# Will this change to a Trainium2 kernel pass its check?

The kernel runs 3 model parts in a row (unet, mamba780, pythia1b) on the 8 cores of one Trainium2 chip. It is written with Tile and Bass and kept as a source tree under src/, which a build step joins into one file. The check builds it, runs it in the instruction-level simulator with the race detector on, and compares the outputs with a reference. The source before the change passes.

## The change

~~~diff
--- a/src/mamba/mix.py
+++ b/src/mamba/mix.py
@@ -1,5 +1,5 @@
 from concourse import mybir
-from src.mamba.config import POS, SEG
+from src.mamba.config import POS, SEG, VAL
 from src.mamba.plan import G_O
 ALU = mybir.AluOpType
 TURN, SUM = (2, 3), (6, 7, 2)
@@ -36,7 +36,10 @@
     s.act.hold(V, gated[m])
     n = s.dve.up(V.tensor_tensor(out=y[:, m, :], in0=y2[:, m, :], in1=sg[:, m, :], op=ALU.mult))
     s.dve.hold(A, n)
+    if m < VAL - 1:
+        s.act.up(A.activation(out=y2[:, m, :], in_=y[:, m, :], func=mybir.ActivationFunctionType.Square))
+    else:
+        s.dve.chain(V)
+        s.dve.up(V.tensor_tensor(out=y2[:, m, :], in0=y[:, m, :], in1=y[:, m, :], op=ALU.mult))
     s.act.up(A.activation(out=yg[:, m, :], in_=y[:, m, :], func=mybir.ActivationFunctionType.Copy, scale=col[:, G_O + m : G_O + m + 1]))
-    s.dve.chain(V)
-    s.dve.up(V.tensor_tensor(out=y2[:, m, :], in0=y[:, m, :], in1=y[:, m, :], op=ALU.mult))
 
--- a/src/mamba/project.py
+++ b/src/mamba/project.py
@@ -47,10 +47,9 @@
             s.act.hold(T, spent[-1])
             for i, out in enumerate((b0[:, 0:POS], b1[:, 0:256], b1[:, 256:384])):
                 ins = T.matmul(out, lhsT=uc[:, PUT, 128 * i : 128 * i + 128], rhs=uc[:, GET, 128 * i : POS], start=True, stop=True)
-            s.pe.hold(V, s.pe.up(ins))
-            s.dve.up(V.tensor_copy(out=link[:, 0:384], in_=b0[:, 0:384]))
-            s.dve.up(V.tensor_copy(out=link[:, 384:768], in_=b1[:, 0:384]))
-            s.dve.chain(V)
+            s.pe.hold(A, s.pe.up(ins))
+            s.act.up(A.copy(out=link[:, 0:384], in_=b0[:, 0:384]))
+            s.act.hold(V, s.act.up(A.copy(out=link[:, 384:768], in_=b1[:, 0:384])))
         def fades(m):
             for head in (2 * m, 2 * m + 1):
                 faded[head] = s.dve.up(V.tensor_tensor(out=fade[:, head, :], in0=fade[:, head, :], in1=link[:, :], op=ALU.mult))
@@ -68,9 +67,9 @@
         ready = decay.rows(k, s, ready)
         convolve(GET)
         for m in range(VAL):
+            spread(m)
             matmuls(wu, 128 * m)
             convolve(m)
-            spread(m)
         s.pe.done(wu)
         preload(k, SILU)
         soften(PUT)
@@ -102,5 +101,6 @@
         s.pe.owns(a["ma.wdt"], a["ones"], a["upto"], a["eye"], a["sel"], a["mask"], a["ident"])
         s.act.owns(col)
         s.dve.owns(a["ma.na"], a["ma.per"], a["ma.rs"], a["ma.skip"], R, x, link, col)
+        s.act.owns(link)
         s.all_own(acc, uc, sg, fade, *(a["ma." + n] for n in ("dt", "dta", "d3", "nrun", "R3", "run", "lo", "vd", "y", "y2", "yg")), *a.bank)
 
--- a/src/pythia/layer.py
+++ b/src/pythia/layer.py
@@ -13,5 +13,5 @@
     gather(k.tc, (a["py.all"][:, :, :], a["py.part"][:, :, :].rearrange("p n b -> p (n b)"), "R p n -> S p R n", None))
 def store(k, outs):
     finish.run(k)
-    k.nc.sync.dma_start(out=outs[2][:, :], in_=k.arena["py.rowsout"][:, :])
+    k.nc.scalar.dma_start(out=outs[2][:, :], in_=k.arena["py.rowsout"][:, :])
 
--- a/src/pythia/setup.py
+++ b/src/pythia/setup.py
@@ -1,5 +1,6 @@
 from concourse import mybir
 from src.common import columns
+from src.common.warm import busy
 from src.pythia.config import PART, SCALE
 from src.pythia.plan import ROWS, at
 ALU = mybir.AluOpType
@@ -40,6 +41,7 @@
                     at = 128 * (4 * t + b)
                     ins = T.transpose(out=half[:, at : at + 128], in_=raw[:, 4 * (g - 3 * part) + b, 128 * t : 128 * t + 128], identity=a["ident"][:, :])
             s.pe.hold(e, s.pe.up(ins))
+            busy(k, s, 3, 5)
             src = half[:, :].rearrange("p (t b s) -> p t b s", t=PART, b=4)
             line.up((A.copy if even else V.tensor_copy)(out=keys[:, :, 4 * g : 4 * g + 4, :], in_=src))
         s.pe.owns(raw, a["ident"])
--- a/src/schedule.py
+++ b/src/schedule.py
@@ -51,7 +51,7 @@
     unet.conv2(k)
     pythia_setup.turn_keys(k, 0)
     unet_setup.cut(k)
-    warm(k, "warm3", 6)
+    warm(k, "warm3", 2)
     gate(a["un.H0b1"])
     mamba_load.inputs(k, ins)
     mamba_load.outputs(k, ins)
@@ -60,7 +60,7 @@
     warm(k, "warm4", 6)
     unet.finish(k)
     gate(a["un.mixallc"])
-    pythia_load.attention(k, ins, ("w_v", "w_o"))
+    pythia_load.attention(k, ins, ("w_v",))
     mamba_setup.vectors(k, 7)
     pythia_setup.vectors(k, 7)
     warm(k, "warm5", 12)
@@ -68,6 +68,7 @@
     pythia_load.attention(k, ins, ("w_q", "w_k"))
     pythia_load.cache(k, ins)
     pythia_load.up(k, ins)
+    pythia_load.attention(k, ins, ("w_o",))
     mamba.enter(k)
     unet.store(k, outs)
     mamba.body(k)
--- a/src/unet/load.py
+++ b/src/unet/load.py
@@ -30,7 +30,7 @@
 def attention(k, ins):
     for n in "kqv":
         w = k.arena["un.w" + n]
-        k.stream.load("un.w" + n, [(w, w[:, :, :], ins["unet_w_" + n][:, :].rearrange("(p t) n -> p t n", t=ROW))])
+        k.stream.load("un.w" + n, [(w, w[:, :, :], ins["unet_w_" + n][:, :].rearrange("(p t) n -> p t n", t=ROW)[:, :, bass.ds(k.pid % 2 * 128, STEP)])])
 def output(k, ins):
     a, st = k.arena, k.stream
     rows = ins["unet_w_o"][:, :].rearrange("(g r) n -> r g n", r=GROUP)
--- a/src/unet/plan.py
+++ b/src/unet/plan.py
@@ -1,5 +1,5 @@
 from src.common.arena import BF16, F32
-from src.unet.config import GROUP, HALF, POS, ROW, SIDE, TAPS
+from src.unet.config import HALF, POS, ROW, SIDE, STEP, TAPS
 def place(a):
     a.pack(
         "vec", 0,
@@ -13,7 +13,7 @@
     end = a.pack(
         "u", 0,
         ("un.w1", [128, TAPS, ROW, 160], BF16), ("un.w2", [128, TAPS, ROW, 160], BF16),
-        *((f"un.w{n}", [128, ROW, GROUP], BF16) for n in "kqv"), ("un.w3", [128, ROW, 128], BF16),
+        *((f"un.w{n}", [128, ROW, STEP], BF16) for n in "kqv"), ("un.w3", [128, ROW, 128], BF16),
         ("un.wo", [128, 8, 160], BF16), ("un.wo3", [64, 4, 160], BF16),
         ("un.x", [128, 4, 160], BF16), ("un.y", [128, 4, 160], BF16), ("un.x1", [128, 4, 160], BF16),
         *((f"un.{n}", [128, w], F32) for n, w in (("cbb1", 160), ("cbb2", 160), ("bob", 160), ("bvb", 192))),
--- a/src/unet/setup.py
+++ b/src/unet/setup.py
@@ -1,5 +1,5 @@
 import concourse.bass as bass
-from src.unet.config import EOF_SCALE, SIDE, STEP
+from src.unet.config import EOF_SCALE, SIDE
 def pads(k):
     nc, a = k.nc, k.arena
     with k.sections.open("un.pads") as s:
@@ -35,7 +35,7 @@
         s.all_own(a.bank[bank])
 def cut(k):
     nc, a = k.nc, k.arena
-    V, two, third = nc.vector, bass.ds(k.vpid % 2 * STEP, 128), slice(128, 192)
+    V, two, third = nc.vector, bass.ds(k.vpid % 2 * 64, 128), bass.ds((k.vpid + 1) % 2 * 128, 64)
     wk, wq, wv = (a["un.w" + n] for n in "kqv")
     with k.sections.open("un.cut") as s:
         up = s.dve.up
~~~

## Review

The change touches mix.py, project.py, layer.py, pythia/setup.py, schedule.py, unet/load.py, unet/plan.py and unet/setup.py. Which source files exist under src, so that each of the touched orders can be followed to where it is set?

~~~text
$ wc -l src/*
    1 src/NAME
  206 src/build.py
   43 src/common/arena.py
    9 src/common/columns.py
   61 src/common/consts.py
   14 src/common/exchange.py
   14 src/common/kit.py
   17 src/common/norm.py
   50 src/common/order.py
   28 src/common/stream.py
    4 src/common/tables.py
    9 src/common/warm.py
   16 src/main.py
   12 src/mamba/config.py
   75 src/mamba/decay.py
   26 src/mamba/layer.py
   29 src/mamba/load.py
   41 src/mamba/mix.py
   27 src/mamba/plan.py
   76 src/mamba/prep.py
  105 src/mamba/project.py
   35 src/mamba/rows.py
   30 src/mamba/setup.py
   57 src/mamba/tail.py
   63 src/pythia/attend.py
    9 src/pythia/config.py
   28 src/pythia/finish.py
   16 src/pythia/layer.py
   27 src/pythia/load.py
   45 src/pythia/mlp.py
   56 src/pythia/norm.py
   32 src/pythia/plan.py
   40 src/pythia/qkv.py
   48 src/pythia/setup.py
   86 src/schedule.py
   99 src/unet/attend.py
   12 src/unet/config.py
   42 src/unet/conv.py
   32 src/unet/layer.py
   39 src/unet/load.py
   67 src/unet/norm.py
   26 src/unet/out.py
   41 src/unet/plan.py
   42 src/unet/qkv.py
   47 src/unet/setup.py
 1882 total
~~~

The listing showed 44 Python files, with the order helpers in src/common/order.py (50 lines). What do up, hold, chain, owns, done and all_own in that file do to semaphores and tile ownership?

~~~text
$ cat -n src/common/order.py | sed -n '1,50p'
1	from contextlib import contextmanager
2	SETS = 6
3	LINES = ("pe", "act", "dve", "pool", "aux")
4	def views(tensors):
5	    return [t[:] for t in {t.name: t for t in tensors}.values()]
6	class Count:
7	    def __init__(self, tc, name):
8	        self.sem, self.n, self.tensors, self.early = tc.alloc_semaphore(name), 0, [], {}
9	    def up(self, ins, by=1):
10	        ins.then_inc(self.sem, by)
11	        self.n += by
12	        return self.n
13	    def hold(self, engine, n=None):
14	        n = self.n if n is None else n
15	        if n > 0:
16	            engine.wait_ge(self.sem, n)
17	    def owns(self, *tensors):
18	        self.tensors += tensors
19	    def done(self, *tensors):
20	        self.early.setdefault(self.n, []).extend(tensors)
21	    def chain(self, engine):
22	        self.hold(engine)
23	class Section:
24	    def __init__(self, counts):
25	        for c in counts:
26	            c.n, c.tensors, c.early = 0, [], {}
27	        self.pe, self.act, self.dve, self.pool, self.aux = counts
28	        self.rows, self.values, self.sums = [], [], []
29	    def all_own(self, *tensors):
30	        for c in (self.pe, self.act, self.dve, self.pool, self.aux):
31	            if c.n:
32	                c.owns(*tensors)
33	class Sections:
34	    def __init__(self, tc):
35	        self.tc, self.turn = tc, 0
36	        self.sets = [[Count(tc, f"{line}{i}") for line in LINES] for i in range(SETS)]
37	    @contextmanager
38	    def open(self, name):
39	        counts = self.sets[self.turn % SETS]
40	        self.turn += 1
41	        done, s, nc = {}, Section(counts), self.tc.nc
42	        with self.tc.tile_critical(name=name, done=done):
43	            yield s
44	            for c, engine in zip(counts, (nc.tensor, nc.scalar, nc.vector, nc.gpsimd)):
45	                if c.n in c.early and c.tensors:
46	                    c.hold(engine)
47	                    c.up(engine.nop())
48	            for c in counts:
49	                for n, tensors in sorted({**c.early, **({c.n: c.early.get(c.n, []) + c.tensors} if c.n else {})}.items()):
50	                    done[(c.sem, n)] = views(tensors)
~~~

The listing showed src/mamba/project.py with 105 lines, where spread moves ahead of the matmuls and its copies change engine. Which waits do spread, fades, convolve and matmuls hold before the change?

~~~text
$ cat -n src/mamba/project.py | sed -n '1,80p'
1	from concourse import mybir
2	from src.common.tables import EXP, SILU, SOFTPLUS, preload
3	from src.common.warm import busy
4	from src.mamba import decay, mix, plan
5	from src.mamba.config import GET, IN, POS, PUT, VAL
6	ALU = mybir.AluOpType
7	ACT = mybir.ActivationFunctionType
8	PROJ = (0, 1)
9	def run(k):
10	    nc, a = k.nc, k.arena
11	    T, A, V, col = nc.tensor, nc.scalar, nc.vector, a["ma.col"]
12	    h, wu, wz, R, x, acc, uc, sg, link, fade = (a["ma." + n] for n in ("h", "wu", "wz", "R", "x", "acc", "uc", "sg", "link", "fade"))
13	    with k.sections.open("ma.project") as s:
14	        banks, freed, mixed, soft, spent = [], [], {}, {}, []
15	        def matmuls(w, at):
16	            n = len(banks)
17	            bank = a.bank[PROJ[n % 2]]
18	            if n >= 2:
19	                s.dve.hold(T, freed[n - 2])
20	            for c in range(IN):
21	                ins = T.matmul(bank[:, 0:POS], lhsT=w[:, c, at : at + 128], rhs=h[:, c, :], start=c == 0, stop=c == IN - 1)
22	            banks.append((bank[:, 0:POS], s.pe.up(ins)))
23	        def scale(out):
24	            bank, n = banks[len(freed)]
25	            s.pe.hold(V, n)
26	            freed.append(s.dve.up(V.tensor_tensor(out=out, in0=bank, in1=R[:, :], op=ALU.mult)))
27	        def convolve(m):
28	            u, out, tap = x[:, len(mixed) % 2, :], acc[:, m, :], lambda j: col[:, plan.tap(m, j) : plan.tap(m, j) + 1]
29	            if len(mixed) >= 2:
30	                s.dve.hold(V, list(mixed.values())[-2])
31	            scale(u)
32	            s.dve.chain(V)
33	            s.dve.up(V.tensor_scalar(out=out, in0=u, scalar1=tap(3), scalar2=None, op0=ALU.mult))
34	            for back in (1, 2, 3):
35	                s.dve.chain(V)
36	                mixed[m] = s.dve.up(V.scalar_tensor_tensor(out=out[:, back:], in0=u[:, 0 : POS - back], scalar=tap(3 - back), in1=out[:, back:], op0=ALU.mult, op1=ALU.add))
37	        def soften(m):
38	            s.dve.hold(A, mixed[m])
39	            soft[m] = s.act.up(A.activation(out=uc[:, m, :], in_=acc[:, m, :], func=ACT.Silu))
40	        def gates(m):
41	            scale(sg[:, m, :])
42	            s.dve.hold(A)
43	            gated[m] = s.act.up(A.activation(out=sg[:, m, :], in_=sg[:, m, :], func=ACT.Silu))
44	        def links():
45	            s.act.hold(T, soft[GET])
46	            b0, b1 = a.bank[4], a.bank[5]
47	            s.act.hold(T, spent[-1])
48	            for i, out in enumerate((b0[:, 0:POS], b1[:, 0:256], b1[:, 256:384])):
49	                ins = T.matmul(out, lhsT=uc[:, PUT, 128 * i : 128 * i + 128], rhs=uc[:, GET, 128 * i : POS], start=True, stop=True)
50	            s.pe.hold(V, s.pe.up(ins))
51	            s.dve.up(V.tensor_copy(out=link[:, 0:384], in_=b0[:, 0:384]))
52	            s.dve.up(V.tensor_copy(out=link[:, 384:768], in_=b1[:, 0:384]))
53	            s.dve.chain(V)
54	        def fades(m):
55	            for head in (2 * m, 2 * m + 1):
56	                faded[head] = s.dve.up(V.tensor_tensor(out=fade[:, head, :], in0=fade[:, head, :], in1=link[:, :], op=ALU.mult))
57	        def spread(m):
58	            for head in (2 * m, 2 * m + 1):
59	                decay.spread(k, s, head, ready, spent)
60	        gated, faded = {}, {}
61	        preload(k, SOFTPLUS)
62	        ready = decay.steps(k, s)
63	        preload(k, EXP)
64	        matmuls(wu, 128 * PUT)
65	        ready = decay.sums(k, s, ready)
66	        convolve(PUT)
67	        matmuls(wu, 128 * GET)
68	        ready = decay.rows(k, s, ready)
69	        convolve(GET)
70	        for m in range(VAL):
71	            matmuls(wu, 128 * m)
72	            convolve(m)
73	            spread(m)
74	        s.pe.done(wu)
75	        preload(k, SILU)
76	        soften(PUT)
77	        soften(GET)
78	        soften(0)
79	        matmuls(wz, 0)
80	        gates(0)
~~~

The two files answered: Count.chain holds an engine on its own line's latest count, and project.py lines 70 to 73 issue matmuls, convolve, spread. The hazards so far are link readers, banks 4 and 5, and the PROJ bank order. What follows line 80 and what owns link?

~~~text
$ cat -n src/mamba/project.py | sed -n '78,105p'
78	        soften(0)
79	        matmuls(wz, 0)
80	        gates(0)
81	        matmuls(wz, 128)
82	        links()
83	        fades(0)
84	        mix.turn(k, s, 0, soft)
85	        gates(1)
86	        soften(1)
87	        mix.heads(k, s, 0, faded)
88	        matmuls(wz, 256)
89	        s.pe.done(wz, h)
90	        fades(1)
91	        mix.turn(k, s, 1, soft)
92	        mix.gate(k, s, 0, gated)
93	        soften(2)
94	        mix.heads(k, s, 1, faded)
95	        gates(2)
96	        fades(2)
97	        mix.turn(k, s, 2, soft)
98	        mix.gate(k, s, 1, gated)
99	        mix.heads(k, s, 2, faded)
100	        busy(k, s, 6, PROJ[0])
101	        mix.gate(k, s, 2, gated)
102	        s.pe.owns(a["ma.wdt"], a["ones"], a["upto"], a["eye"], a["sel"], a["mask"], a["ident"])
103	        s.act.owns(col)
104	        s.dve.owns(a["ma.na"], a["ma.per"], a["ma.rs"], a["ma.skip"], R, x, link, col)
105	        s.all_own(acc, uc, sg, fade, *(a["ma." + n] for n in ("dt", "dta", "d3", "nrun", "R3", "run", "lo", "vd", "y", "y2", "yg")), *a.bank)
~~~

Lines 78 to 105 showed that link is owned by the dve line and links runs at line 82 between the gate matmuls and fades(0). Which banks and waits does decay.spread use, now that it precedes matmuls and convolve?

~~~text
$ cat -n src/mamba/decay.py | sed -n '1,75p'
1	from concourse import mybir
2	from src.mamba.config import IN, POS, SEG
3	ALU = mybir.AluOpType
4	ACT = mybir.ActivationFunctionType
5	DT, COL, ROW = 2, 3, 2
6	PAIRS = ((4, 5), (6, 7))
7	def steps(k, s):
8	    nc, a = k.nc, k.arena
9	    T, V, h, w, dt, dta = nc.tensor, nc.vector, a["ma.h"], a["ma.wdt"], a["ma.dt"], a["ma.dta"]
10	    bank, flat = a.bank[DT], dt[:, :, :].rearrange("p i h -> p (i h)")
11	    for i in range(3):
12	        acc = bank[:, 6 * i : 6 * i + 6]
13	        for c in range(IN):
14	            ins = T.matmul(acc, lhsT=h[:, c, 128 * i : 128 * i + 128], rhs=w[:, c, :], start=c == 0, stop=c == IN - 1)
15	    s.pe.hold(V, s.pe.up(ins))
16	    for i in range(3):
17	        s.dve.up(V.scalar_tensor_tensor(out=dt[:, i, :], in0=bank[:, 6 * i : 6 * i + 6], scalar=a["ma.rs"][:, i : i + 1], in1=a["ma.per"][:, 12:18], op0=ALU.mult, op1=ALU.add))
18	    s.dve.hold(nc.scalar)
19	    s.act.hold(V, s.act.up(nc.scalar.activation(out=flat, in_=flat, func=ACT.Softplus)))
20	    rate, d3 = a["ma.na"][:, :].unsqueeze(1).to_broadcast([128, 3, 6]), a["ma.d3"]
21	    s.dve.up(V.tensor_tensor(out=dta[:, :, :], in0=dt[:, :, :], in1=rate, op=ALU.mult))
22	    s.dve.chain(V)
23	    for term in range(3):
24	        ready = s.dve.up(V.tensor_copy(out=d3[:, :, 6 * term : 6 * term + 6], in_=dta[:, :, :]))
25	        s.dve.chain(V)
26	        if term < 2:
27	            s.dve.up(V.tensor_tensor(out=dta[:, :, :], in0=dta[:, :, :], in1=d3[:, :, 6 * term : 6 * term + 6], op=ALU.subtract))
28	            s.dve.chain(V)
29	    return ready
30	def sums(k, s, ready):
31	    nc, a = k.nc, k.arena
32	    T, V, d3, upto, nrun, col = nc.tensor, nc.vector, a["ma.d3"], a["upto"], a["ma.nrun"], a.bank[COL]
33	    s.dve.hold(T, ready)
34	    for i in range(3):
35	        for r in range(i + 1):
36	            for term in range(3):
37	                lhs = upto[:, :] if r == i else a["ones"][:, :]
38	                ins = T.matmul(col[:, 6 * i : 6 * i + 6], lhsT=lhs, rhs=d3[:, r, 6 * term : 6 * term + 6], start=r == 0 and term == 0, stop=r == i and term == 2)
39	    s.pe.hold(V, s.pe.up(ins))
40	    return s.dve.up(V.tensor_scalar_mul(nrun[:, :, :].rearrange("p i h -> p (i h)"), col[:, 0:18], -1.0))
41	def rows(k, s, ready):
42	    nc, a = k.nc, k.arena
43	    T, V, R3, row = nc.tensor, nc.vector, a["ma.R3"], a.bank[ROW]
44	    s.dve.hold(T, ready)
45	    for i in range(3):
46	        ins = T.transpose(out=row[0:6, 128 * i : 128 * i + 128], in_=a["ma.nrun"][:, i, :], identity=a["eye"][:, :])
47	    s.pe.hold(V, s.pe.up(ins))
48	    rest, lo, minus = a["ma.run"], a["ma.lo"], row[0:6, 0:POS]
49	    s.dve.up(V.tensor_scalar_mul(R3[0:6, :], minus, -1.0))
50	    s.dve.chain(V)
51	    s.dve.up(V.scalar_tensor_tensor(out=rest[:, :], in0=minus, scalar=-1.0, in1=R3[0:6, :], op0=ALU.mult, op1=ALU.subtract))
52	    s.dve.chain(V)
53	    s.dve.up(V.tensor_copy(out=lo[:, :], in_=rest[:, :]))
54	    s.dve.chain(V)
55	    s.dve.up(V.tensor_copy(out=R3[32:38, :], in_=lo[:, :]))
56	    return s.dve.up(V.tensor_tensor(out=R3[64:70, :], in0=rest[:, :], in1=lo[:, :], op=ALU.subtract))
57	def spread(k, s, h, ready, spent):
58	    nc, a = k.nc, k.arena
59	    T, A, R3, sel = nc.tensor, nc.scalar, a["ma.R3"], a["sel"]
60	    s.dve.hold(T, ready)
61	    if h >= 2:
62	        s.act.hold(T, spent[h - 2])
63	    banks = [a.bank[b] for b in PAIRS[h % 2]]
64	    marks = []
65	    for i in range(3):
66	        n, out = POS - 128 * i, banks[0][:, 0:POS] if i == 0 else banks[1][:, 256 * (i - 1) : 256 * (i - 1) + POS - 128 * i]
67	        T.matmul(out, lhsT=sel[:, h, :], rhs=R3[:, 128 * i : POS], start=True, stop=False)
68	        ins = T.matmul(out[:, 0:128], lhsT=a["ident"][:, :], rhs=a["mask"][:, :], start=False, stop=True)
69	        if i != 1:
70	            marks.append(s.pe.up(ins))
71	    for i in range(3):
72	        s.pe.hold(A, marks[min(i, 1)])
73	        src = banks[0][:, 0:POS] if i == 0 else banks[1][:, 256 * (i - 1) : 256 * (i - 1) + POS - 128 * i]
74	        n = s.act.up(A.activation(out=a["ma.fade"][:, h, SEG[i] : SEG[i + 1]], in_=src, func=ACT.Exp, bias=a["ma.nrun"][:, i, h : h + 1], scale=1.0))
75	    spent.append(n)
~~~

In decay.py lines 57 to 75 spread holds the tensor engine on ready and spent[h-2] and writes banks 4 to 7, so the moved spread needs no PROJ bank. In mix.py, what reads or overwrites y2 and y around the new Square, and behind which waits?

~~~text
$ cat -n src/mamba/mix.py | sed -n '1,41p'
1	from concourse import mybir
2	from src.mamba.config import POS, SEG
3	from src.mamba.plan import G_O
4	ALU = mybir.AluOpType
5	TURN, SUM = (2, 3), (6, 7, 2)
6	def turn(k, s, m, soft):
7	    nc, a = k.nc, k.arena
8	    T, V, uc, vd, dt, half = nc.tensor, nc.vector, a["ma.uc"], a["ma.vd"], a["ma.dt"], a.half(TURN[m % 2])
9	    s.act.hold(T, soft[m])
10	    if m == 2:
11	        s.dve.hold(T, s.values[0])
12	    for i in range(3):
13	        ins = T.transpose(out=half[:, 128 * i : 128 * i + 128], in_=uc[:, m, 128 * i : 128 * i + 128], identity=a["ident"][:, :])
14	    s.pe.hold(V, s.pe.up(ins))
15	    heads = lambda ap: ap.rearrange("p i (h e) -> p i h e", e=64)
16	    step = dt[:, :, 2 * m : 2 * m + 2].unsqueeze(3).to_broadcast([128, 3, 2, 64])
17	    src = half[:, 0:POS].rearrange("p (i c) -> p i c", i=3)
18	    s.values.append(s.dve.up(V.tensor_tensor(out=heads(vd[:, :, 128 * m : 128 * m + 128]), in0=heads(src), in1=step, op=ALU.mult)))
19	def heads(k, s, m, faded):
20	    a, T = k.arena, k.nc.tensor
21	    vd, fade = a["ma.vd"], a["ma.fade"]
22	    s.dve.hold(T, max(s.values[m], faded[2 * m + 1]))
23	    for b in (0, 1):
24	        head = 2 * m + b
25	        for i in range(3):
26	            out = a.bank[SUM[m]][64 * b : 64 * b + 64, 128 * i : POS]
27	            ins = T.matmul(out, lhsT=vd[:, i, 64 * head : 64 * head + 64], rhs=fade[:, head, SEG[i] : SEG[i + 1]], start=i == 0, stop=i == 2)
28	    s.sums.append(s.pe.up(ins))
29	def gate(k, s, m, gated):
30	    nc, a = k.nc, k.arena
31	    V, A = nc.vector, nc.scalar
32	    uc, sg, y, y2, yg, col = (a["ma." + n] for n in ("uc", "sg", "y", "y2", "yg", "col"))
33	    s.pe.hold(V, s.sums[m])
34	    s.dve.up(V.scalar_tensor_tensor(out=y2[:, m, :], in0=uc[:, m, :], scalar=a["ma.skip"][:, m : m + 1], in1=a.bank[SUM[m]][:, 0:POS], op0=ALU.mult, op1=ALU.add))
35	    s.dve.chain(V)
36	    s.act.hold(V, gated[m])
37	    n = s.dve.up(V.tensor_tensor(out=y[:, m, :], in0=y2[:, m, :], in1=sg[:, m, :], op=ALU.mult))
38	    s.dve.hold(A, n)
39	    s.act.up(A.activation(out=yg[:, m, :], in_=y[:, m, :], func=mybir.ActivationFunctionType.Copy, scale=col[:, G_O + m : G_O + m + 1]))
40	    s.dve.chain(V)
41	    s.dve.up(V.tensor_tensor(out=y2[:, m, :], in0=y[:, m, :], in1=y[:, m, :], op=ALU.mult))
~~~

mix.py lines 35 to 41 gave the y2 order. The kqv tiles of the unet memory plan shrink. Which tiles and sizes stand in src/unet/plan.py, and what follows the end of pack u?

~~~text
$ cat -n src/unet/plan.py | sed -n '1,41p'
1	from src.common.arena import BF16, F32
2	from src.unet.config import GROUP, HALF, POS, ROW, SIDE, TAPS
3	def place(a):
4	    a.pack(
5	        "vec", 0,
6	        ("un.g1", [80, 2], BF16), ("un.b1", [80, 2], BF16), ("un.g2", [80, 2], BF16), ("un.b2", [80, 2], BF16),
7	        ("un.g3", [80, 2], BF16), ("un.b3", [80, 2], BF16),
8	        ("un.bq", [128, 1], BF16), ("un.bk", [128, 1], BF16), ("un.b3kq", [128, 1], BF16), ("un.colf", [128, 3], F32),
9	        ("un.cb1", [2, 160], BF16), ("un.cb2", [1, 160], BF16), ("un.bo", [1, 160], BF16), ("un.bv", [1, 192], BF16),
10	        ("un.st", [80, 8, 6], F32), ("un.mv", [80, 2], F32), ("un.gm", [80, 2], F32), ("un.ga", [80, 2], F32), ("un.var", [80, 1], F32), ("un.A", [80, 2], F32), ("un.B", [80, 2], F32),
11	        ("un.sum", [128, 10], F32), ("un.nmax", [128, 10], F32),
12	    )
13	    end = a.pack(
14	        "u", 0,
15	        ("un.w1", [128, TAPS, ROW, 160], BF16), ("un.w2", [128, TAPS, ROW, 160], BF16),
16	        *((f"un.w{n}", [128, ROW, GROUP], BF16) for n in "kqv"), ("un.w3", [128, ROW, 128], BF16),
17	        ("un.wo", [128, 8, 160], BF16), ("un.wo3", [64, 4, 160], BF16),
18	        ("un.x", [128, 4, 160], BF16), ("un.y", [128, 4, 160], BF16), ("un.x1", [128, 4, 160], BF16),
19	        *((f"un.{n}", [128, w], F32) for n, w in (("cbb1", 160), ("cbb2", 160), ("bob", 160), ("bvb", 192))),
20	        *((f"un.hs{n}{h}{j}", [HALF, SIDE], BF16) for n in "01" for h in "ab" for j in "01"),
21	        *((f"un.H0{h}{j}", [128, ROW // 2, SIDE], BF16) for h in "ab" for j in "01"),
22	    )
23	    turned = end
24	    end = a.pack("u", end, *((f"un.H1{h}{j}", [128, ROW // 2, SIDE], BF16) for h in "ab" for j in "01"))
25	    a.pack("u", 9600, *((f"un.w{n}2", [128, ROW, w], BF16) for n, w in (("k", 128), ("q", 128), ("v", 192))))
26	    a.pack(
27	        "u", 0,
28	        ("un.mixalla", [128, 8, 256], BF16), ("un.mixallb", [128, 8, 128], BF16), ("un.mixallc", [128, 8, 128], BF16), *((f"un.y0s{i}", [128, 160], BF16) for i in range(4)),
29	    )
30	    a.pack(
31	        "u", turned,
32	        ("un.kT", [128, POS], BF16), ("un.qT", [128, POS], BF16), ("un.kq3", [128, POS], BF16), ("un.q3", [64, 256], BF16),
33	        ("un.v", [128, 4, 192], BF16), ("un.p", [128, 3, POS], BF16),
34	    )
35	    a.pack(
36	        "u", end,
37	        ("un.pT", [128, 3, POS], BF16), ("un.mix", [128, 4, 192], BF16),
38	        ("un.mixsa", [128, 256], BF16), ("un.mixsb", [128, 128], BF16), ("un.mixsc", [128, 128], BF16), ("un.mixs3", [64, 256], BF16),
39	        ("un.mixall3", [64, 4, POS], BF16),
40	    )
41	    a.pack("keep", 0, *((f"y0.{i}", [128, 1536], BF16) for i in range(4)))
~~~

plan.py line 25 pins un.wk2 to un.wv2 at byte 9600. Hazards now also include that fixed offset against the shifted un.w tiles. What are STEP, GROUP, ROW and TAPS, pid and vpid, and which imports stand in the unet files?

~~~text
$ grep -rnE '\bpid\b|vpid|STEP|GROUP|^ROW|ROW =|TAPS|SIDE =|HALF =|import .*bass|VAL\b.*=|SEG\b.*=' src
src/mamba/mix.py:27:            ins = T.matmul(out, lhsT=vd[:, i, 64 * head : 64 * head + 64], rhs=fade[:, head, SEG[i] : SEG[i + 1]], start=i == 0, stop=i == 2)
src/mamba/config.py:6:VAL = MINE // 128
src/mamba/config.py:8:TAPS = 4
src/mamba/config.py:11:SEG = (0, 384, 640, 768)
src/mamba/config.py:12:GROUP = CH // 8
src/mamba/layer.py:4:ROWS = "rows"
src/mamba/decay.py:5:DT, COL, ROW = 2, 3, 2
src/mamba/decay.py:74:        n = s.act.up(A.activation(out=a["ma.fade"][:, h, SEG[i] : SEG[i + 1]], in_=src, func=ACT.Exp, bias=a["ma.nrun"][:, i, h : h + 1], scale=1.0))
src/mamba/rows.py:1:import concourse.bass as bass
src/mamba/rows.py:3:from src.mamba.config import GROUP, VAL
src/mamba/rows.py:19:        freed.append(s.act.up(A.copy(out=part[:, 2 * n : 2 * n + 2, i, :], in_=bank[:, 0:384].rearrange("p (s c) -> p s c", c=GROUP))))
src/mamba/rows.py:24:def finish(k, pid):
src/mamba/rows.py:33:            s.pool.up(P.tensor_tensor(out=y1s[:, i, :], in0=total[:, i, :], in1=y0[:, bass.ds(pid * GROUP, GROUP)], op=ALU.add))
src/mamba/plan.py:3:ROWS = 35
src/mamba/load.py:1:import concourse.bass as bass
src/mamba/load.py:12:        todo.append((rows, rows[TAP + 3 * j : TAP + 3 * j + 3, :], cut(line[bass.ds(k.pid * MINE, MINE)])))
src/mamba/load.py:25:    st.group("ma.wu", [(u, u[:, :, MINE:], w[:, :, 3072:3328]), (u, u[:, :, 0:MINE], w[:, :, bass.ds(k.pid * MINE, MINE)])])
src/pythia/plan.py:4:ROWS = sum(n for _, n in VECTORS)
src/pythia/qkv.py:6:Q, K, VAL, ROPE = 0, 1, 2, (3, 4)
src/pythia/qkv.py:36:            s.dve.up(V.tensor_scalar(out=vn[:, n, :], in0=a.bank[VAL][:, B * n : B * n + B], scalar1=col[:, bias : bias + 1], scalar2=None, op0=ALU.add))
src/common/kit.py:12:        self.pid, self.apid = nc.sync.partition_id(), nc.scalar.partition_id()
src/common/kit.py:13:        self.vpid, self.ppid = nc.vector.partition_id(), nc.gpsimd.partition_id()
src/common/exchange.py:2:GROUPS = [list(range(8))]
src/common/exchange.py:5:    with tc.collective(replica_groups=GROUPS, shared_outs=[p[0] for p in parts], sems=len(parts), stream=stream) as cc:
src/common/exchange.py:11:    with tc.collective(replica_groups=GROUPS, shared_outs=[p[0] for p in parts], shared_ins=[p[1] for p in parts], sems=len(parts), stream=stream) as cc:
src/unet/config.py:3:ROW = 10
src/unet/config.py:4:TAPS = 3
src/unet/config.py:6:SIDE = POS // 2 + 2
src/unet/config.py:7:HALF = MINE // 2
src/unet/config.py:11:GROUP = 5 * HEAD
src/unet/config.py:12:STEP = 3 * HEAD
src/unet/setup.py:1:import concourse.bass as bass
src/unet/setup.py:2:from src.unet.config import EOF_SCALE, SIDE, STEP
src/unet/setup.py:22:ROWS = (("cb1", 2, "cbb1"), ("cb2", 1, "cbb2"), ("bo", 1, "bob"), ("bv", 1, "bvb"))
src/unet/setup.py:38:    V, two, third = nc.vector, bass.ds(k.vpid % 2 * STEP, 128), slice(128, 192)
src/unet/plan.py:2:from src.unet.config import GROUP, HALF, POS, ROW, SIDE, TAPS
src/unet/plan.py:15:        ("un.w1", [128, TAPS, ROW, 160], BF16), ("un.w2", [128, TAPS, ROW, 160], BF16),
src/unet/plan.py:16:        *((f"un.w{n}", [128, ROW, GROUP], BF16) for n in "kqv"), ("un.w3", [128, ROW, 128], BF16),
src/unet/conv.py:5:from src.unet.config import ROW, TAPS
src/unet/conv.py:25:                for j in range(TAPS):
(51 lines in all)
~~~

The grep gave STEP as 3 times HEAD and GROUP as 5 times HEAD, ROW 10, TAPS 3, and pid from nc.sync at kit.py line 12. src/mamba/plan.py has 27 lines. At which fixed or running offsets do the mamba weights and tiles lie, and do they share pack u with unet tiles?

~~~text
$ cat -n src/mamba/plan.py | sed -n '1,27p'
1	from src.common.arena import BF16, F32
2	from src.mamba.config import IN, MINE, POS, VAL
3	ROWS = 35
4	G_A, G_O, TAP = 0, 12, 15
5	def tap(m, j):
6	    return TAP + 3 * j + m if m < VAL else TAP + 12 + 2 * j + m - VAL
7	def weights(a):
8	    a.pack("w1", 0, ("ma.wu", [128, IN, MINE + 256], BF16), ("ma.wz", [128, IN, MINE], BF16), ("ma.h", [128, IN, POS], BF16))
9	    a.pack("w2", 0, ("ma.wdt", [128, IN, 6], BF16), ("ma.wo", [128, VAL, 1536], BF16))
10	    a.pack(
11	        "vec", 2560,
12	        ("ma.rows", [ROWS, 128], BF16), ("ma.col", [128, ROWS], F32), ("ma.head", [1, 18], BF16), ("ma.per", [128, 18], F32), ("ma.skip", [128, 3], F32), ("ma.na", [128, 6], F32),
13	    )
14	def place(a):
15	    at = a.pack("u", 32768, ("ma.junk", [128, 1280], BF16), ("ma.dg", [128, 3, 128], F32), ("ma.R", [128, POS], F32), ("ma.x", [128, 2, POS], F32))
16	    at = a.pack("u", at, ("ma.acc", [128, VAL + 2, POS], F32))
17	    at = a.pack("u", at, ("ma.uc", [128, VAL + 2, POS], BF16), ("ma.sg", [128, VAL, POS], BF16), ("ma.vd", [128, 3, MINE], BF16), ("ma.link", [128, 768], BF16))
18	    at = a.pack("u", at, ("ma.fade", [128, 6, 768], BF16), ("ma.y", [128, VAL, POS], BF16), ("ma.y2", [128, VAL, POS], BF16), ("ma.yg", [128, VAL, POS], BF16))
19	    a.pack(
20	        "u", at,
21	        ("ma.R3", [96, POS], BF16), ("ma.run", [6, POS], F32), ("ma.lo", [6, POS], BF16), ("ma.dtb", [128, 6], F32),
22	        ("ma.ss", [128, 3, 3], F32), ("ma.rs", [128, 3], F32), ("ma.dt", [128, 3, 6], F32), ("ma.dta", [128, 3, 6], F32), ("ma.d3", [128, 3, 18], BF16), ("ma.nrun", [128, 3, 6], F32),
23	        ("ma.res", [128, 12, 24], BF16), ("ma.mid", [128, 12, 24], F32), ("ma.tot", [128, 27], F32), ("xp", [128, 16, 24], BF16),
24	        ("ma.pay", [128, 342], BF16), ("ma.pays", [128, 8, 342], BF16),
25	    )
26	    a.pack("u", 32768, ("ma.part", [128, 8, 3, 192], BF16), ("ma.sum", [128, 3, 192], BF16), ("ma.y1s", [128, 3, 192], BF16))
27	    a.pack("u", 32768 + 2560 + 1536 + 1536 + 3072 + 7680, ("ma.y1", [128, 3, 1536], BF16))
~~~

Mamba tiles start at byte 32768 of zone u, and unet tiles above 19200 now shift by the shrunken kqv. The kqv cut indices now change. How does cut in src/unet/setup.py use two and third for wk, wq, wv and w3?

~~~text
$ cat -n src/unet/setup.py | sed -n '1,47p'
1	import concourse.bass as bass
2	from src.unet.config import EOF_SCALE, SIDE, STEP
3	def pads(k):
4	    nc, a = k.nc, k.arena
5	    with k.sections.open("un.pads") as s:
6	        for n in "01":
7	            for h, col in (("a", 0), ("b", SIDE - 1)):
8	                for j in "01":
9	                    hs = a[f"un.hs{n}{h}{j}"]
10	                    s.pool.up(nc.gpsimd.memset(hs[:, col : col + 1], 0.0))
11	                    s.pool.owns(hs)
12	def columns(k):
13	    nc, a = k.nc, k.arena
14	    col, kq = a["un.colf"], a["un.b3kq"]
15	    with k.sections.open("un.columns") as s:
16	        V = nc.vector
17	        s.dve.up(V.tensor_copy(out=col[:, 0:1], in_=a["un.bk"][:, :]))
18	        s.dve.up(V.tensor_scalar_mul(col[:, 1:2], a["un.bq"][:, :], EOF_SCALE))
19	        s.dve.up(V.tensor_copy(out=col[0:64, 2:3], in_=kq[0:64, :]))
20	        s.dve.up(V.tensor_scalar_mul(col[64:128, 2:3], kq[64:128, :], EOF_SCALE))
21	        s.dve.owns(col, kq, a["un.bk"], a["un.bq"])
22	ROWS = (("cb1", 2, "cbb1"), ("cb2", 1, "cbb2"), ("bo", 1, "bob"), ("bv", 1, "bvb"))
23	def spread(k, bank, first, last):
24	    nc, a = k.nc, k.arena
25	    with k.sections.open("un.spread") as s:
26	        for row, n, out in ROWS[first:last]:
27	            src, dst = a["un." + row], a["un." + out]
28	            s.dve.hold(nc.tensor)
29	            s.pe.up(nc.tensor.matmul(a.bank[bank][:, 0 : dst.shape[1]], lhsT=a["ones"][0:n, 0:128], rhs=src[0:n, :], start=True, stop=True))
30	            s.pe.hold(nc.vector)
31	            s.dve.up(nc.vector.tensor_copy(out=dst[:, :], in_=a.bank[bank][:, 0 : dst.shape[1]]))
32	            s.pe.owns(src)
33	            s.dve.owns(dst)
34	        s.pe.owns(a["ones"])
35	        s.all_own(a.bank[bank])
36	def cut(k):
37	    nc, a = k.nc, k.arena
38	    V, two, third = nc.vector, bass.ds(k.vpid % 2 * STEP, 128), slice(128, 192)
39	    wk, wq, wv = (a["un.w" + n] for n in "kqv")
40	    with k.sections.open("un.cut") as s:
41	        up = s.dve.up
42	        up(V.tensor_copy(out=a["un.w3"][:, :, 0:64], in_=wk[:, :, third]))
43	        up(V.tensor_copy(out=a["un.w3"][:, :, 64:128], in_=wq[:, :, third]))
44	        for w, n in ((wk, "k"), (wq, "q"), (wv, "v")):
45	            up(V.tensor_copy(out=a[f"un.w{n}2"][:, :, 0:128], in_=w[:, :, two]))
46	        up(V.tensor_copy(out=a["un.wv2"][:, :, 128:192], in_=wv[:, :, third]))
47	        s.dve.owns(wk, wq, wv, *(a["un." + n] for n in ("w3", "wk2", "wq2", "wv2")))
~~~

The kqv load gains a dynamic column start on k.pid. Does src/unet/load.py import bass and STEP, and what do its other loads look like?

~~~text
$ cat -n src/unet/load.py | sed -n '1,39p'
1	import concourse.bass as bass
2	from src.unet.config import GROUP, ROW, STEP
3	def pair(ins, name):
4	    return ins["unet_" + name][:].rearrange("(q j) -> q j", j=2)
5	def first(k, ins):
6	    a, st = k.arena, k.stream
7	    st.load("un.x", [(a["un.x"], a["un.x"][:, :, :], ins["unet_x"][:, :].rearrange("(i p) c -> p i c", p=128))])
8	    st.group("un.vec", [(a[t], a[t][:, :], pair(ins, n)) for t, n in (("un.g1", "g_r1"), ("un.b1", "b_r1"))])
9	def vectors(k, ins):
10	    a, st = k.arena, k.stream
11	    row = lambda n: ins[n][:].rearrange("(o c) -> o c", o=1)
12	    st.group("un.rows", [
13	        (a["un.cb1"], a["un.cb1"][0:1, :], row("unet_b_c1c")), (a["un.cb1"], a["un.cb1"][1:2, :], ins["unet_time"][:, :]),
14	        (a["un.cb2"], a["un.cb2"][:, :], row("unet_b_c2c")), (a["un.bo"], a["un.bo"][:, :], row("unet_b_o")),
15	    ] + [(a[t], a[t][:, :], pair(ins, n)) for t, n in (("un.g2", "g_r2"), ("un.b2", "b_r2"), ("un.g3", "g_at"), ("un.b3", "b_at"))])
16	def conv(k, ins, t, name):
17	    w = k.arena[t]
18	    k.stream.load(t, [(w, w[:, :, :, :], ins[name][:, :, :].rearrange("j (p t) n -> p j t n", t=ROW))])
19	def columns(k, ins):
20	    a, st = k.arena, k.stream
21	    first = k.pid // 2 * GROUP
22	    two, third = bass.ds(first + k.pid % 2 * STEP, 128), bass.ds(first + 128, 64)
23	    col = lambda n: ins[n][:].rearrange("(c o) -> c o", o=1)
24	    row = ins["unet_b_v"][:].rearrange("(o c) -> o c", o=1)
25	    st.group("un.cols", [
26	        (a["un.bk"], a["un.bk"][:, :], col("unet_b_k")[two, :]), (a["un.bq"], a["un.bq"][:, :], col("unet_b_q")[two, :]),
27	        (a["un.b3kq"], a["un.b3kq"][0:64, :], col("unet_b_k")[third, :]), (a["un.b3kq"], a["un.b3kq"][64:128, :], col("unet_b_q")[third, :]),
28	        (a["un.bv"], a["un.bv"][:, 0:128], row[:, two]), (a["un.bv"], a["un.bv"][:, 128:192], row[:, third]),
29	    ])
30	def attention(k, ins):
31	    for n in "kqv":
32	        w = k.arena["un.w" + n]
33	        k.stream.load("un.w" + n, [(w, w[:, :, :], ins["unet_w_" + n][:, :].rearrange("(p t) n -> p t n", t=ROW))])
34	def output(k, ins):
35	    a, st = k.arena, k.stream
36	    rows = ins["unet_w_o"][:, :].rearrange("(g r) n -> r g n", r=GROUP)
37	    wo, wo3 = a["un.wo"], a["un.wo3"]
38	    st.group("un.wo", [(wo, wo[:, h::2, :], rows[STEP * h : STEP * h + 128, :, :]) for h in (0, 1)])
39	    st.load("un.wo3", [(wo3, wo3[:, :, :], rows[128:192, :, :])])
~~~

Cut and load showed columns 128 to 192 shared, so the local starts 0 or 64 and 128 or 0 match the sliced load; bass and STEP are imported in unet/load.py. Shifted un.mixs and un.mixall3 tiles are sent and received in gathers. Which sends and stores does src/unet/layer.py open?

~~~text
$ cat -n src/unet/layer.py | sed -n '1,32p'
1	from src.common.exchange import gather
2	from src.unet import attend, conv, norm, out
3	CHANNELS = "R (p a) c -> S (R p) a c"
4	def spread(k, n, m):
5	    a = k.arena
6	    gather(k.tc, *((a[f"un.H{m}{h}{j}"][:, :, :], a[f"un.hs{n}{h}{j}"][:, :], CHANNELS, {"p": 16}) for h in "ab" for j in "01"))
7	def both(k, m):
8	    return [[k.arena[f"un.H{m}{h}{j}"] for j in "01"] for h in "ab"]
9	def enter(k):
10	    norm.first(k, k.arena["un.x"], 0)
11	    spread(k, 0, 0)
12	def conv1(k):
13	    a = k.arena
14	    conv.run(k, "un.conv1", both(k, 0), a["un.w1"], a["un.cbb1"], None, a["un.y"], 2, 1, True)
15	    spread(k, 1, 1)
16	def conv2(k):
17	    a = k.arena
18	    conv.run(k, "un.conv2", both(k, 1), a["un.w2"], a["un.cbb2"], a["un.x"], a["un.x1"], 3, 0, False)
19	    spread(k, 0, 0)
20	def attention(k):
21	    a, tc = k.arena, k.tc
22	    attend.run(k, both(k, 0))
23	    third, slots = a["un.mixall3"][:, :, :].rearrange("p g (h n) -> p (g h) n", h=2), "R p n -> S p R n"
24	    pair = lambda t: (a[f"un.mixall{t}"][:, :, :], a[f"un.mixs{t}"][:, :], slots, None)
25	    gather(tc, pair("a"), pair("b"), (third, a["un.mixs3"][:, :], slots, None), pair("c"))
26	def finish(k):
27	    a = k.arena
28	    out.run(k)
29	    gather(k.tc, *((a[f"y0.{i}"][:, 0:1280], a[f"un.y0s{i}"][:, :], "R p c -> S p (R c)", None) for i in range(4)))
30	def store(k, outs):
31	    for i in range(4):
32	        k.nc.sync.dma_start(out=outs[0][128 * i : 128 * i + 128, :], in_=k.arena[f"y0.{i}"][:, 0:1280])
~~~

layer.py lines 22 to 25 showed the mixs gathers. Completion of those sends before later alias writes was not read and stays open. Does the changed kernel pass?

## Verdict

1. Links: link copies move from vector to scalar. Vector now waits for the second copy's act count, which lies above every earlier spread count, so fades find link and fade ready; act and dve both own link.
2. Spread now precedes matmuls: decay.py lines 60 to 62 wait for ready and spent, not for the PROJ banks; done(wu) still follows the last wu matmul.
3. Square: scalar waits for n at mix.py line 38, after vector's read of y2; the last slice keeps chain. all_own gives y2 an act count.
4. Columns: even cores load 0 to 191, odd cores 128 to 319. Local starts 0 or 64, and 128 or 0, give the old columns.
5. Memory: un.w1 and un.w2 take 9600 bytes each (3*10*160*2). The packs at 9600 take 8960 (10*448*2) and end at 18560, below un.wk at 19200. Shifted tiles meet mamba aliases.
6. The weightiest risk is the shifted aliases against gather sends; send completion was not read and stays open, but likely is tracked by Tile. No failing order was found.

Forecast: passes.

## The check

~~~text
tile_stack_unet_mamba780_pythia1b.py: 43 modules, 1726 lines
Relative error of output 0 in the simulator: 3.511e-03
Relative error of output 1 in the simulator: 5.477e-03
Relative error of output 2 in the simulator: 5.969e-03
1 passed
~~~

## What the pass rests on

The check passed with errors of 3.511e-03, 5.477e-03 and 5.969e-03. It does not show whether Tile itself tracks the sends of the shifted tiles; the race detector reported no missing order between them and the later alias writes. The patch takes away the vector engine's wait on the scalar link copies in project.py. Does that wait alone keep fades behind the copies?

The act.hold on vector in links is the wait that puts fades behind the scalar copies that write link. Without it, vector goes from the scale in gates(0) to fades(0). Scalar must first wait for that scale, run the gate's Silu, then wait for the links matmuls, so its copies come later. fades(0) should read link bytes that scalar has not written in this run, last written through another tensor on those bytes, such as an un.H tile.

~~~diff
--- a/src/mamba/project.py
+++ b/src/mamba/project.py
@@ -49,7 +49,7 @@
                 ins = T.matmul(out, lhsT=uc[:, PUT, 128 * i : 128 * i + 128], rhs=uc[:, GET, 128 * i : POS], start=True, stop=True)
             s.pe.hold(A, s.pe.up(ins))
             s.act.up(A.copy(out=link[:, 0:384], in_=b0[:, 0:384]))
-            s.act.hold(V, s.act.up(A.copy(out=link[:, 384:768], in_=b1[:, 0:384])))
+            s.act.up(A.copy(out=link[:, 384:768], in_=b1[:, 0:384]))
         def fades(m):
             for head in (2 * m, 2 * m + 1):
                 faded[head] = s.dve.up(V.tensor_tensor(out=fade[:, head, :], in0=fade[:, head, :], in1=link[:, :], op=ALU.mult))
~~~

The build likely succeeds. The run likely stops with a bad read of ma_link by a vector instruction of fades at project.py line 55, potentially conflicting with a tensor on the same bytes; a data race is the second possibility.

~~~text
tile_stack_unet_mamba780_pythia1b.py: 43 modules, 1726 lines
E   concourse.bass_interp.WorkerFailure: Worker process crashed during simulation: 1 (exit code 1), 2 (exit code 1), 3 (exit code 1), 4 (exit code 1), 5 (exit code 1), 6 (exit code 1), 7 (exit code 1), 8 (exit code 1)
E   Worker 1 raised RuntimeError: Attempt to read data for sbuf tensor timed_kernel/ma_link_217 (id: 122) accessed memory that's potentially conflicting with
E     - timed_kernel/un_H0b1_166 (debug: Some(OpDebugInfo(OpDebugInfoData { op_name: None, tensorizer_id: None, filename: Some("tile_stack_unet_mamba780_pythia1b.py"), lineno: Some(39), bass_funcname: Some("common_arena__Arena.pack"), kernel_name: Some("test_tile_stack_unet_mamba780_pythia1b:timed_kernel"), 
E     - timed_kernel/un_kT_181 (debug: Some(OpDebugInfo(OpDebugInfoData { op_name: None, tensorizer_id: None, filename: Some("tile_stack_unet_mamba780_pythia1b.py"), lineno: Some(39), bass_funcname: Some("common_arena__Arena.pack"), kernel_name: Some("test_tile_stack_unet_mamba780_pythia1b:timed_kernel"), 
E    [len(self.mem_ids) = 188]
E   caused by RuntimeError: in instruction I-2173: OpDebugInfo(OpDebugInfoData { op_name: None, tensorizer_id: None, filename: Some("tile_stack_unet_mamba780_pythia1b.py"), lineno: Some(546), bass_funcname: Some("mamba_project__run.<locals>.fades"), kernel_name: Some("test_tile_stack_unet_mamba780_pythia1b:timed_kernel"), 
E   (The other workers' errors are in this exception's `raised`, and on stderr.)
1 failed
~~~

## Why

In src/mamba/project.py the copies into ma.link move from vector to scalar, and the same change replaces vector's dve chain by a wait on the act count of the second copy; fades then reads ma.link. The changed kernel passed. With that wait alone removed, the run stopped in fades on a read of ma_link, potentially conflicting with un_H0b1 and un_kT. The runs do not isolate the earlier spread, the Square in mix.py, the bank 5 matmuls, the sliced un.w loads, the shifted tiles, the moved w_o load or the store queue. In both passing versions, vector waited before fades on the count raised by the engine that copied ma.link, dve before the change and act after it, and without the act wait the run failed in fades.

Read before the verdict: src/common/order.py:1-50, src/mamba/project.py:1-80, src/mamba/project.py:78-105, src/mamba/decay.py:1-75, src/mamba/mix.py:1-41, src/unet/plan.py:1-41, src/mamba/plan.py:1-27, src/unet/setup.py:1-47, src/unet/load.py:1-39, src/unet/layer.py:1-32.
